# Will this change to a Trainium2 kernel pass its check?

The kernel runs 3 model parts in a row (qwen306, citri, f5) on the 8 cores of one Trainium2 chip. It is written with Tile and Bass and kept as a source tree under src/, which a build step joins into one file. The check builds it, runs it in the instruction-level simulator with the race detector on, and compares the outputs with a reference. The source before the change passes.

## The change

~~~diff
--- a/src/citri/conv.py
+++ b/src/citri/conv.py
@@ -17,11 +17,12 @@
     work = stat[:OWN, 8:20].rearrange("p (n s) -> p n s", s=6)
     row_stats(k, stat[:OWN, 0:2], halves, work)
     inv_sqrt(k, stat[:OWN, 2:3], stat[:OWN, 1:2], EPS)
+    filler(1)
     mean, scale, move = stat[:OWN, 0:1], stat[:OWN, 2:3], stat[:OWN, 3:4]
     low, high = halves
     nc.vector.scalar_tensor_tensor(move, mean, -1.0, scale, ALU.mult, ALU.mult)
     nc.vector.tensor_scalar(z[:, :384], low, mean, scale, ALU.subtract, ALU.mult)
     nc.scalar.activation(z[:, 384:], high, ACT.Identity, bias=move, scale=scale)
     features(k, B_HT, z, ht, lambda t: k.vec.col(name("g_a", b), t), lambda t: k.vec.col(name("b_a", b), t), "ht")
-    filler(1)
+    filler(2)
 
--- a/src/citri/entry.py
+++ b/src/citri/entry.py
@@ -42,13 +42,11 @@
     gone = sent(k)
     x.receive(0)
     f_mod.add_one(k)
-    q_ffn.rest(k, last_ones, range(3, 9))
-    f_rows.prepare(k)
-    q_ffn.rest(k, last_ones, range(9, 24))
+    f_rows.columns(k)
+    q_ffn.rest(k, last_ones, range(3, 20))
     x.close()
     before, after = neighbours(k, flat, 0)
     nc.vector.tensor_copy(xt[:, :, :HALO], before)
     nc.vector.tensor_copy(xt[:, :, HALO + OWN : WIDE], after)
-    q_ffn.end(k, last_ones)
-    k.stream.fill(2, gone)
+    return last_ones, gone
 
--- a/src/common/stream.py
+++ b/src/common/stream.py
@@ -2,7 +2,7 @@
 from src.common.types import BF16, P, row_bytes
 SLOT = 8192
 RUN = 1024
-SLOTS, EXTRA = 12, (4, 1, 1)
+SLOTS, EXTRA = 12, (4, 2)
 def plan(p, first, grown, shrunk, last):
     p.add("ring", [P, SLOT // 2], BF16, first, last, copies=SLOTS)
     for i, stages in enumerate(zip(grown, shrunk)):
--- a/src/f5/config.py
+++ b/src/f5/config.py
@@ -10,7 +10,7 @@
 COLS = ("core_a", "core_b", "hbm")
 SHARDS = {f"f5_{w}": (None, COLS) for w in ("w_q", "w_k", "w_v", "w_mod")} | {f"f5_{b}": (COLS,) for b in ("b_q", "b_k", "b_v", "b_mod")}
 WIDE = 3 * HEADS * HEAD
-B_MOD, B_SUM, B_ROWS, B_WIDE, B_TRIG, B_FOLD = 7, (3, 4), 2, (3, 4), (3, 4), (0, 1)
+B_MOD, B_SUM, B_ROWS, B_WIDE, B_TRIG, B_FOLD = 7, (3, 4), 2, (3, 4), (3, 4), (1, 2)
 B_QKV, B_SPREAD, B_TURN, B_VT, B_Y1 = (0, 1, 2), 6, (3, 4), 5, 7
 B_S, B_TOP, B_ST, B_PV, B_MIX = ((0, 1, 5, 7), (0, 1, 6, 0)), 7, (3, 4, 5, 2), (0, 1), 6
 B_PROJ, B_PAIR, B_H2, B_UP, B_HT, B_DOWN = (0, 1), 3, (2, 5), (4, 6), (3, 5), (0, 1)
--- a/src/f5/plan.py
+++ b/src/f5/plan.py
@@ -57,10 +57,11 @@
 DOWNS = (0, 2, 1, 3)
 def mod_loads():
     return [Load(f"f.mod{i}", "f5_w_mod", (512 * i, 512 * i + 512), (0, 768)) for i in range(2)]
+def qkv_loads():
+    return [Load("f.wqkv", parts=[Part(f"f5_w_{w}", (0, WIDTH), (0, 128), 128 * i) for i, w in enumerate("qkv")])]
 def loads():
     rows = (0, WIDTH)
-    out = [Load("f.wqkv", parts=[Part(f"f5_w_{w}", rows, (0, 128), 128 * i) for i, w in enumerate("qkv")])]
-    out += [Load(f"f.wo{i}", "f5_w_o", (512 * i, 512 * i + 512), rows) for i in range(2)]
+    out = [Load(f"f.wo{i}", "f5_w_o", (512 * i, 512 * i + 512), rows) for i in range(2)]
     out += [Load(f"f.up{i}", "f5_w_up", (256 * i, 256 * i + 256), (0, HIDDEN)) for i in range(4)]
     out += [Load(f"f.down{i}", "f5_w_down", (512 * i, 512 * i + 512), rows) for i in DOWNS]
     return out
--- a/src/f5/rows.py
+++ b/src/f5/rows.py
@@ -3,14 +3,18 @@
 from src.f5.config import B_ROWS, B_WIDE, HALF, KT, OWN
 from src.f5.mod import vector
 NAMES = ("gate2", "bias2", "gate5", "bias5")
-def prepare(k):
+def columns(k):
     nc, cols = k.nc, k.sb("f.cols")
     for i, (m, bias) in enumerate(((2, "f5_b_o"), (5, "f5_b_down"))):
         nc.vector.tensor_copy(cols[:, 16 * i : 16 * i + 8], vector(k, m))
         nc.vector.tensor_tensor(cols[:, 16 * i + 8 : 16 * i + 16], vector(k, m), k.vec.col(bias, 0, KT), ALU.mult)
-    ps, rows = k.bank(B_ROWS, [32, P], F32, "rows"), k.sb("f.rows")
-    nc.tensor.transpose(ps[:], cols[:], k.consts.ident32[:])
-    nc.gpsimd.memset(rows[:], 0.0)
+    k.nc.gpsimd.memset(k.sb("f.rows")[:], 0.0)
+def turn(k):
+    ps = k.bank(B_ROWS, [32, P], F32, "rows")
+    k.nc.tensor.transpose(ps[:], k.sb("f.cols")[:], k.consts.ident32[:])
+    return ps
+def split(k, ps):
+    nc, rows = k.nc, k.sb("f.rows")
     nc.vector.tensor_copy(rows[:32, 0, :], ps[:])
     nc.vector.tensor_tensor(rows[:32, 1, :], ps[:], rows[:32, 0, :], ALU.subtract)
 def pick(k, v):
--- a/src/qwen306/config.py
+++ b/src/qwen306/config.py
@@ -7,6 +7,6 @@
 SHARDS = {"qwen306_w_q": (None, COLS), "qwen306_w_k": (None, COLS), "qwen306_w_v": (None, COLS)}
 B_S, B_ST, B_PV, B_QKV, B_TURN = 0, (2, 3, 4), 5, 6, 7
 B_XT, B_EARLY = (2, 3, 4), (6, 0, 1)
-B_PROJ, B_H2, B_GATE, B_UP, B_HID, B_DOWN = (6, 7), (4, 5), (0, 2), (1, 3), (4, 5), (6, 7, 3)
+B_PROJ, B_H2, B_GATE, B_UP, B_HID, B_DOWN = (6, 7), (4, 5), (0, 2), (1, 3), (4, 5), (6, 7, 5)
 PARTS = ((0, 512), (512, 768), (768, 1024))
 
--- a/src/qwen306/ffn.py
+++ b/src/qwen306/ffn.py
@@ -55,7 +55,6 @@
         for name in (f"q.{w}{j}{half}" for w in ("gate", "up") for half in range(2)):
             k.stream.done(name)
         k.stream.eager = False
-    k.stream.fill(3)
 def feed(k, ps, n, a, b):
     w = k.stream.take(f"q.down{n // 4}")[:, n % 4, a:b]
     return k.nc.tensor.matmul(ps[:], lhsT=k.sb("q.hidt", n // 4)[:, n % 4, :], rhs=w, start=n == 0, stop=n == 4 * BLOCKS - 1)
--- a/src/qwen306/pipeline.py
+++ b/src/qwen306/pipeline.py
@@ -18,12 +18,12 @@
     qkv.leave(k, 0, ps)
     boot.turn_rows(k)
     qkv.scales(k, 0)
-    qkv.turn_x(k, 2, B_XT[2])
+    k.stream.fill(SLOTS, qkv.turn_x(k, 2, B_XT[2]))
     ps = qkv.project(k, 1, B_EARLY[2])
     boot.turn_columns(k)
     qkv.row_square(k, 1)
     qkv.leave(k, 1, ps)
-    k.stream.fill(SLOTS, qkv.turn_x(k, 3, B_XT[0]))
+    qkv.turn_x(k, 3, B_XT[0])
     ps = qkv.project(k, 2, B_EARLY[0])
     qkv.rope(k, 0)
     qkv.scales(k, 1)
@@ -83,10 +83,9 @@
             step(k, j)
             if j == 1:
                 k.stream.grow(0)
-                k.stream.fill(3)
+                k.stream.fill(4)
             if j == 3:
                 k.stream.grow(1)
-                k.stream.grow(2)
                 proj.send_early(k, x)
         attn.turn_mix(k, TILES - 1)
         proj.send_late(k, x)
--- a/src/schedule.py
+++ b/src/schedule.py
@@ -42,7 +42,7 @@
     first, last = STAGES[0], STAGES[-1]
     consts.plan(p, first, last)
     vectors.plan(p, sheets, first, last)
-    stream.plan(p, first, ("q_attn", "q_late", "q_late"), ("q_ffn", "q_ffn", "c_1"), last)
+    stream.plan(p, first, ("q_attn", "q_late"), ("q_ffn", "q_ffn"), last)
     warm.plan(p, first, last)
     q_plan.buffers(p)
     c_plan.buffers(p)
@@ -56,7 +56,7 @@
         k.arena = Arena(make_plan(sheets), sbuf, psum)
         k.vec = vectors.Vectors(k, sheets)
         q, c = q_plan.loads(), [(c_plan.ups(b), c_plan.downs(b)) for b in range(2)]
-        loads = q[:4] + f_plan.mod_loads() + q[4:] + sum(c[0], []) + sum(c[1], []) + f_plan.loads()
+        loads = q[:4] + f_plan.mod_loads() + q[4:] + sum(c[0], []) + f_plan.qkv_loads() + sum(c[1], []) + f_plan.loads()
         k.stream = stream.Stream(k, loads)
         boot(k)
         f5(k, citri(k, qwen(k)))
@@ -96,26 +96,32 @@
     return x
 def citri(k, x):
     with k.tc.manual_schedule(engines={ENG.PE, ENG.Activation, ENG.DVE, ENG.Pool}):
-        c_entry.enter(k, x)
+        last_ones, gone = c_entry.enter(k, x)
         banks, wide = c_conv.open_banks(k), []
         c_conv.convolve(k, 0, banks, k.sb("c.xt"))
         for b in range(2):
             x = c_squeeze.open_exchange(k, b, [] if b else [q_out.arrivals(k)])
             c_squeeze.half_scale(k, b)
-            def filler(late):
-                if late == b == 0:
-                    wide.extend(f_rows.pick(k, v) for v in range(2))
-                    f_rows.leave(k, 0, wide[0])
-                    warm.hold(k, c_config.B_HT[0], 3)
-                elif b == 0:
-                    f_rows.leave(k, 1, wide[1])
-                elif not late:
-                    wide.append(f_rows.pick(k, 3))
-                    f_rows.leave(k, 3, wide[3])
-                    warm.hold(k, c_config.B_HT[0], 4)
-                else:
-                    f_fold.clear(k)
-                    c_squeeze.residual(k, gate, y)
+            def filler(step):
+                if step == 0 and b == 0:
+                    wide.append(f_rows.turn(k))
+                    q_ffn.rest(k, last_ones, range(20, 24))
+                    warm.hold(k, c_config.B_HT[1], 6)
+                elif step == 0:
+                    f_rows.leave(k, 2, f_rows.pick(k, 2))
+                    warm.hold(k, c_config.B_HT[0], 5)
+                elif step == 1 and b == 0:
+                    f_rows.split(k, wide[0])
+                    f_rows.leave(k, 0, f_rows.pick(k, 0))
+                elif step == 2:
+                    f_rows.leave(k, 2 * b + 1, f_rows.pick(k, 2 * b + 1))
+                    if b == 0:
+                        q_ffn.end(k, last_ones)
+                        k.stream.fill(4, gone)
+                    else:
+                        f_fold.clear(k)
+                        c_squeeze.residual(k, gate, y)
+                        f_fold.weights(k)
             c_conv.norm(k, b, banks, filler)
             if b == 0:
                 q_out.send(k, x)
@@ -126,16 +132,11 @@
             if b == 0:
                 moves, banks = f_fold.moves(k) + biases.moves(k, "f.bup", [("f5_b_up", 0)]), c_conv.open_banks(k)
                 c_conv.convolve(k, 1, banks, k.sb("c.xt"), last=False)
-                k.stream.fill(3, gone)
+                k.stream.fill(5, gone)
                 stream.burst(k, "small2", moves)
-                k.stream.fill(1)
-                wide.append(f_rows.pick(k, 2))
-                f_rows.leave(k, 2, wide[2])
+                warm.hold(k, c_config.B_HOLD, 3)
             else:
-                k.stream.shrink(2)
-                f_fold.weights(k)
-                f_fold.corrections(k)
-                f_fold.tables(k)
+                warm.hold(k, c_config.B_HOLD, 10)
             x.close()
             c_squeeze.pool(k, b)
             gate = c_squeeze.gate(k, b)
@@ -148,10 +149,12 @@
             c_squeeze.final(k, gate, y, tiles)
             f_entry.send(k, x, part)
         f_entry.note(k, x)
-        warm.hold(k, f_config.B_VT, 10)
         k.stream.fill(6, sent(k))
         c_out.share(k, x)
         f_qkv.preset(k)
+        f_fold.corrections(k)
+        f_fold.tables(k)
+        warm.hold(k, f_config.B_VT, 4)
     return x
 def f5(k, x):
     with k.tc.manual_schedule(engines={ENG.PE, ENG.Activation, ENG.DVE, ENG.SP, ENG.Pool}):
~~~

## Review

The diff drops the third extra stage from EXTRA in src/common/stream.py, removes k.stream.fill(3) in src/qwen306/ffn.py, and moves several fill counts. This read starts from the stream.py hunk: how do plan, fill, grow, shrink, take and done place a load in a slot, and what orders a slot's reuse?

~~~text
$ cat -n src/common/stream.py | sed -n '1,80p'
1	from src.common.order import wait_for
2	from src.common.types import BF16, P, row_bytes
3	SLOT = 8192
4	RUN = 1024
5	SLOTS, EXTRA = 12, (4, 1, 1)
6	def plan(p, first, grown, shrunk, last):
7	    p.add("ring", [P, SLOT // 2], BF16, first, last, copies=SLOTS)
8	    for i, stages in enumerate(zip(grown, shrunk)):
9	        p.add(f"ring.{i}", [P, SLOT // 2], BF16, *stages, copies=EXTRA[i])
10	def place_of(slot):
11	    if slot < SLOTS:
12	        return "ring", slot
13	    slot -= SLOTS
14	    for step, n in enumerate(EXTRA):
15	        if slot < n:
16	            return f"ring.{step}", slot
17	        slot -= n
18	class Part:
19	    def __init__(self, source, rows, cols, at=0):
20	        self.source, self.rows, self.cols, self.at = source, rows, cols, at
21	def split(source, rows, cols):
22	    cuts = [*range(cols[0], cols[1], RUN), cols[1]]
23	    return [Part(source, rows, (a, b), a - cols[0]) for a, b in zip(cuts, cuts[1:])]
24	class Load:
25	    def __init__(self, name, source=None, rows=None, cols=None, parts=None):
26	        self.name, self.parts = name, parts or split(source, rows, cols)
27	        rows = self.parts[0].rows
28	        self.shape = [P, (rows[1] - rows[0]) // P, sum(p.cols[1] - p.cols[0] for p in self.parts)]
29	        assert row_bytes(self.shape, BF16) <= SLOT, name
30	    def moves(self, tile, ins):
31	        for p in self.parts:
32	            (r0, r1), (c0, c1) = p.rows, p.cols
33	            yield tile[:, :, p.at : p.at + c1 - c0], ins[p.source][r0:r1, c0:c1].rearrange("(k p) c -> p k c", p=P)
34	class Stream:
35	    def __init__(self, k, loads):
36	        self.k, self.loads, self.next, self.freed, self.eager = k, loads, 0, set(), True
37	        self.free, self.usable, self.retired = list(range(SLOTS)), SLOTS, set()
38	        self.tiles, self.slots = {}, {}
39	        self.sems = [k.tc.alloc_semaphore(f"ring{i}") for i in range(SLOTS + sum(EXTRA))]
40	    def fill(self, count, after=None):
41	        while count and self.free and self.next < len(self.loads):
42	            load, slot = self.loads[self.next], self.free.pop(0)
43	            t = self.k.arena.fresh(*place_of(slot), load.shape)
44	            with self.k.tc.tile_critical(name=f"load_{load.name}", done={(self.sems[slot], 16 * len(load.parts)): [t]}) as section:
45	                for dst, src in load.moves(t, self.k.ins):
46	                    self.k.nc.sync.dma_start(dst, src).then_inc(self.sems[slot], 16)
47	            if after is not None:
48	                wait_for(self.k, section, after, "the wires carry an exchange until then")
49	                after = None
50	            self.tiles[load.name], self.slots[load.name] = t, slot
51	            self.next += 1
52	            count -= 1
53	    def take(self, name):
54	        return self.tiles[name]
55	    def done(self, name):
56	        assert name in self.tiles and name not in self.freed, name
57	        self.freed.add(name)
58	        if self.slots[name] not in self.retired:
59	            self.free.append(self.slots[name])
60	        if self.eager:
61	            self.fill(1)
62	    def grow(self, step):
63	        first = self.usable
64	        self.usable += EXTRA[step]
65	        self.free += range(first, self.usable)
66	    def shrink(self, step):
67	        first = SLOTS + sum(EXTRA[:step])
68	        self.retired |= set(range(first, first + EXTRA[step]))
69	        self.free = [s for s in self.free if s not in self.retired]
70	def burst(k, name, moves, engine=None, after=None, slot=None):
71	    tiles = []
72	    if slot is None and "late" not in k.bursts:
73	        k.bursts["late"] = k.tc.alloc_semaphore("burst")
74	    sem = k.bursts["late"] if slot is None else k.stream.sems[slot]
75	    for t, _, _ in moves:
76	        if not any(t is u for u in tiles):
77	            tiles.append(t)
78	    with k.tc.tile_critical(name=f"burst_{name}", done={(sem, 16 * len(moves)): tiles}) as section:
79	        for _, dst, src in moves:
80	            (engine or k.nc.sync).dma_start(dst, src).then_inc(sem, 16)
~~~

The lines show that fill places loads in list order in the first free slot, that done frees a slot, and that done and shrink keep a retired slot off the free list. Starting from the names in the diff: where in src/ are fill, grow, shrink, done, eager, last_ones, B_DOWN and B_ROWS used?

~~~text
$ grep -rnE 'stream\.(fill|grow|shrink|done|eager)|B_DOWN|B_ROWS|B_FOLD|B_HOLD|last_ones|B_H2\b|B_HID\b' src
src/citri/squeeze.py:1:from src.citri.config import B_HOLD, B_SE, HALO, KT, OWN, SQUEEZE, TOKENS, WIDE, name
src/citri/squeeze.py:36:    ps, cols = k.bank(B_HOLD, [P, 8], F32, "ex"), [slice(t * P, (t + 1) * P) for t in range(KT)]
src/citri/config.py:7:B_XT, B_U, B_HT, B_HID, B_Y, B_SE, B_HOLD = 7, (0, 1), (2, 6), (3, 4, 0, 1), (5, 7), 6, 2
src/citri/mlp.py:1:from src.citri.config import B_HID, B_Y, HT, KT, OWN
src/citri/mlp.py:6:GROUP = HT // len(B_HID)
src/citri/mlp.py:12:    outs = [k.sb(f"c.hid{b}", g) for g in range(len(B_HID))]
src/citri/mlp.py:13:    thin.layer(k, f"c_up{b}", B_HID, outs, pairs, ACT.Gelu_apprx_tanh, [ht, k.sb(f"c.bup{b}"), k.consts.ones, *weights])
src/citri/mlp.py:15:        k.stream.done(f"c.up{b}{i}")
src/citri/mlp.py:26:        k.stream.done(f"c.down{b}{i}")
src/citri/entry.py:34:    last_ones = q_ffn.open_rest(k)
src/citri/entry.py:35:    q_ffn.rest(k, last_ones, range(3))
src/citri/entry.py:45:    q_ffn.rest(k, last_ones, range(3, 9))
src/citri/entry.py:47:    q_ffn.rest(k, last_ones, range(9, 24))
src/citri/entry.py:52:    q_ffn.end(k, last_ones)
src/citri/entry.py:53:    k.stream.fill(2, gone)
src/schedule.py:129:                k.stream.fill(3, gone)
src/schedule.py:131:                k.stream.fill(1)
src/schedule.py:135:                k.stream.shrink(2)
src/schedule.py:152:        k.stream.fill(6, sent(k))
src/schedule.py:169:        k.stream.fill(stream.SLOTS, sent(k))
src/qwen306/proj.py:5:from src.qwen306.config import B_GATE, B_H2, B_PROJ, EPS, FIRST_B, LEN_B, WIDTH
src/qwen306/proj.py:33:        k.stream.done(name)
src/qwen306/proj.py:36:    ps = flip(k, B_H2[n], [xg[:, (4 * n + i) * P : (4 * n + i + 1) * P] for i in range(4)], P, "h2t")
src/qwen306/config.py:10:B_PROJ, B_H2, B_GATE, B_UP, B_HID, B_DOWN = (6, 7), (4, 5), (0, 2), (1, 3), (4, 5), (6, 7, 3)
src/qwen306/ffn.py:3:from src.qwen306.config import B_DOWN, B_GATE, B_HID, B_UP, KT, PARTS
src/qwen306/ffn.py:22:    turned = [k.bank(B_HID[j], [P, 4, P], BF16, "hidt") for j in range(2)]
src/qwen306/ffn.py:23:    sums = [k.bank(B_DOWN[n], [P, b - a], F32, "down") for n, (a, b) in enumerate(PARTS[:2])]
src/qwen306/ffn.py:52:    k.stream.shrink(0)
src/qwen306/ffn.py:53:    k.stream.shrink(1)
src/qwen306/ffn.py:56:            k.stream.done(name)
src/qwen306/ffn.py:57:        k.stream.eager = False
src/qwen306/ffn.py:58:    k.stream.fill(3)
src/qwen306/ffn.py:63:    return k.bank(B_DOWN[2], [P, PARTS[2][1] - PARTS[2][0]], F32, "rest")
src/qwen306/ffn.py:71:        k.stream.done(f"q.down{j}")
src/qwen306/pipeline.py:26:    k.stream.fill(SLOTS, qkv.turn_x(k, 3, B_XT[0]))
src/qwen306/pipeline.py:85:                k.stream.grow(0)
src/qwen306/pipeline.py:86:                k.stream.fill(3)
src/qwen306/pipeline.py:88:                k.stream.grow(1)
src/qwen306/pipeline.py:89:                k.stream.grow(2)
src/qwen306/pipeline.py:103:    k.stream.fill(SLOTS, gone)
(53 lines in all)
~~~

The grep listed 40 of 53 lines: shrink(0) and shrink(1) stand at src/qwen306/ffn.py lines 52 and 53, and the "rest" bank, B_DOWN[2], moves from 3 to 5, which B_HID[1] and citri's B_Y[0] also name. Lines 22 to 71 of that file decide: when does bank 5 hold "hidt", what do rest and end read, and when are slots freed?

~~~text
$ cat -n src/qwen306/ffn.py | sed -n '14,74p'
14	    for n in steps:
15	        name, i = ("gate", "up")[n // 4], n % 4
16	        w = k.stream.take(f"q.{name}00")[:, i, :512]
17	        k.nc.tensor.matmul(banks[n // 4][0][:], lhsT=k.sb("q.h2t")[:, i, :], rhs=w, start=i == 0, stop=False)
18	def run(k, banks, filler, read):
19	    nc, s, done = k.nc, Steps(), {}
20	    pe, act, dve = Line(k, "pe", nc.tensor), Line(k, "act", nc.scalar), Line(k, "dve", nc.vector)
21	    (gate, up), x1, y0 = banks, k.sb("q.x1"), k.sb("q.y0")
22	    turned = [k.bank(B_HID[j], [P, 4, P], BF16, "hidt") for j in range(2)]
23	    sums = [k.bank(B_DOWN[n], [P, b - a], F32, "down") for n, (a, b) in enumerate(PARTS[:2])]
24	    with k.tc.tile_critical(name="ffn", done=done):
25	        for j in range(BLOCKS):
26	            project(k, j, s, pe, act, dve, gate[j % 2], up[j % 2])
27	            if j:
28	                turn(k, j - 1, s, pe, act, dve, turned[(j - 1) % 2])
29	            written, last = filler(j)
30	            s.fill = dve.step(last)
31	            done.setdefault(dve.at(s.fill), []).extend(written)
32	        for n, (a, b) in enumerate(PARTS[:2]):
33	            for block in range(BLOCKS):
34	                if n == 0 and block == 2:
35	                    turn(k, BLOCKS - 1, s, pe, act, dve, turned[(BLOCKS - 1) % 2])
36	                if n == 0:
37	                    pe.until(act, s.copy[block])
38	                for i in range(4):
39	                    last = feed(k, sums[n], 4 * block + i, a, b)
40	            at = pe.step(last)
41	            dve.until(pe, at)
42	            out = dve.step(nc.vector.tensor_tensor(y0[:, a:b], sums[n][:], x1[:, a:b], ALU.add))
43	        for j in range(BLOCKS // 2):
44	            done.setdefault(pe.at(s.up[2 * j + 1]), []).extend(weights(k, j))
45	        for j in range(BLOCKS):
46	            done.setdefault(act.at(s.copy[j]), []).append(k.sb("q.hidt", j))
47	        done.setdefault(pe.at(s.turn[-1]), []).extend([k.sb("q.h2t"), k.sb("q.hid", 0), k.sb("q.hid", 1)])
48	        done.setdefault(act.at(s.copy[-1]), []).extend(gate + turned)
49	        done.setdefault(dve.at(s.fill), []).extend(up + [k.sb("q.act", 0), k.sb("q.act", 1), k.sb("q.stat2"), k.consts.ident] + read)
50	        done.setdefault(pe.at(at), []).extend([k.sb("q.hidt", j) for j in range(BLOCKS)] + [k.stream.take(f"q.down{j}") for j in range(BLOCKS)])
51	        done.setdefault(dve.at(out), []).extend(sums + [x1, y0])
52	    k.stream.shrink(0)
53	    k.stream.shrink(1)
54	    for j in range(BLOCKS // 2):
55	        for name in (f"q.{w}{j}{half}" for w in ("gate", "up") for half in range(2)):
56	            k.stream.done(name)
57	        k.stream.eager = False
58	    k.stream.fill(3)
59	def feed(k, ps, n, a, b):
60	    w = k.stream.take(f"q.down{n // 4}")[:, n % 4, a:b]
61	    return k.nc.tensor.matmul(ps[:], lhsT=k.sb("q.hidt", n // 4)[:, n % 4, :], rhs=w, start=n == 0, stop=n == 4 * BLOCKS - 1)
62	def open_rest(k):
63	    return k.bank(B_DOWN[2], [P, PARTS[2][1] - PARTS[2][0]], F32, "rest")
64	def rest(k, ps, steps):
65	    for n in steps:
66	        feed(k, ps, n, *PARTS[2])
67	def end(k, ps):
68	    a, b = PARTS[2]
69	    k.nc.vector.tensor_tensor(k.sb("q.y0")[:, a:b], ps[:], k.sb("q.x1")[:, a:b], ALU.add)
70	    for j in range(BLOCKS):
71	        k.stream.done(f"q.down{j}")
72	def weights(k, j):
73	    return [k.stream.take(f"q.{w}{j}{half}") for w in ("gate", "up") for half in range(2)]
74	def project(k, j, s, pe, act, dve, gate, up):
~~~

The same grep output names src/schedule.py lines 129 to 169 for fill and shrink, and src/citri/entry.py lines 34 to 53 for rest and end. This read of src/schedule.py asks in which order filler, the squeeze, the mlp, the fills and the fold calls stand around the hunks.

~~~text
$ cat -n src/schedule.py | sed -n '84,160p'
84	    x = c_entry.open_exchange(k)
85	    f_mod.send(k, x)
86	    with k.tc.manual_schedule(engines={ENG.PE, ENG.Activation, ENG.DVE}):
87	        q_proj.project(k, 0)
88	        q_proj.project(k, 1, lambda: q_proj.turn(k, 0))
89	        banks = q_ffn.open_banks(k)
90	        q_ffn.begin(k, banks, range(6))
91	        q_proj.turn(k, 1)
92	        q_ffn.begin(k, banks, range(6, 8))
93	        q_proj.scale(k)
94	        q_proj.done(k)
95	        q_ffn.run(k, banks, lambda j: c_entry.make_taps(k, j // 3, j % 3), [k.sb(f"vec.{s.name}") for s in k.sheets])
96	    return x
97	def citri(k, x):
98	    with k.tc.manual_schedule(engines={ENG.PE, ENG.Activation, ENG.DVE, ENG.Pool}):
99	        c_entry.enter(k, x)
100	        banks, wide = c_conv.open_banks(k), []
101	        c_conv.convolve(k, 0, banks, k.sb("c.xt"))
102	        for b in range(2):
103	            x = c_squeeze.open_exchange(k, b, [] if b else [q_out.arrivals(k)])
104	            c_squeeze.half_scale(k, b)
105	            def filler(late):
106	                if late == b == 0:
107	                    wide.extend(f_rows.pick(k, v) for v in range(2))
108	                    f_rows.leave(k, 0, wide[0])
109	                    warm.hold(k, c_config.B_HT[0], 3)
110	                elif b == 0:
111	                    f_rows.leave(k, 1, wide[1])
112	                elif not late:
113	                    wide.append(f_rows.pick(k, 3))
114	                    f_rows.leave(k, 3, wide[3])
115	                    warm.hold(k, c_config.B_HT[0], 4)
116	                else:
117	                    f_fold.clear(k)
118	                    c_squeeze.residual(k, gate, y)
119	            c_conv.norm(k, b, banks, filler)
120	            if b == 0:
121	                q_out.send(k, x)
122	            c_mlp.up(k, b)
123	            next_y = c_mlp.down(k, b, lambda half, ps: c_squeeze.sums(k, b, half, ps))
124	            c_squeeze.send(k, b, x)
125	            gone, y = sent(k), next_y
126	            if b == 0:
127	                moves, banks = f_fold.moves(k) + biases.moves(k, "f.bup", [("f5_b_up", 0)]), c_conv.open_banks(k)
128	                c_conv.convolve(k, 1, banks, k.sb("c.xt"), last=False)
129	                k.stream.fill(3, gone)
130	                stream.burst(k, "small2", moves)
131	                k.stream.fill(1)
132	                wide.append(f_rows.pick(k, 2))
133	                f_rows.leave(k, 2, wide[2])
134	            else:
135	                k.stream.shrink(2)
136	                f_fold.weights(k)
137	                f_fold.corrections(k)
138	                f_fold.tables(k)
139	            x.close()
140	            c_squeeze.pool(k, b)
141	            gate = c_squeeze.gate(k, b)
142	            if b == 0:
143	                c_squeeze.between(k, gate, y)
144	                c_conv.convolve(k, 1, banks, k.sb("c.gy"), first=False)
145	        k.nc.scalar.preload_act_table_set("natural_log_exp_and_others")
146	        x = f_entry.open_exchange(k)
147	        for part, tiles in enumerate(f_config.PARTS):
148	            c_squeeze.final(k, gate, y, tiles)
149	            f_entry.send(k, x, part)
150	        f_entry.note(k, x)
151	        warm.hold(k, f_config.B_VT, 10)
152	        k.stream.fill(6, sent(k))
153	        c_out.share(k, x)
154	        f_qkv.preset(k)
155	    return x
156	def f5(k, x):
157	    with k.tc.manual_schedule(engines={ENG.PE, ENG.Activation, ENG.DVE, ENG.SP, ENG.Pool}):
158	        banks = f_qkv.open_banks(k)
159	        f_qkv.run(k, x, banks)
160	        x.close()
~~~

The lines show that rest reads q.hidt and q.down in citri, that end now runs inside norm, and that the burst small2 follows a fill. The hazards are which slots hold q.down0 to q.down5 once ring.1 has two slots, q.hidt and q.x1 lifetimes, bank 5, and gone. What does src/schedule.py lines 24 to 83 set for stages, arena and loads?

~~~text
$ cat -n src/schedule.py | sed -n '24,83p'
24	from src.qwen306 import boot as q_boot
25	from src.qwen306 import config as q_config
26	from src.qwen306 import ffn as q_ffn
27	from src.qwen306 import out as q_out
28	from src.qwen306 import pipeline as q_pipeline
29	from src.qwen306 import plan as q_plan
30	from src.qwen306 import proj as q_proj
31	STAGES = ("q_boot", "q_attn", "q_late", "q_proj", "q_ffn", "c_0", "c_1", "f_in", "f_attn", "f_proj", "f_ffn", "f_out")
32	def make_sheets():
33	    one, two = vectors.Sheet("one", "q_proj"), vectors.Sheet("two", "q_proj")
34	    for b, sheet in enumerate((one, two)):
35	        for what, n in c_config.VECTORS:
36	            sheet.add(c_config.name(what, b), n)
37	    for v, n in f_config.VECTORS:
38	        two.add(v, n)
39	    return [one, two]
40	def make_plan(sheets):
41	    p = Plan(STAGES)
42	    first, last = STAGES[0], STAGES[-1]
43	    consts.plan(p, first, last)
44	    vectors.plan(p, sheets, first, last)
45	    stream.plan(p, first, ("q_attn", "q_late", "q_late"), ("q_ffn", "q_ffn", "c_1"), last)
46	    warm.plan(p, first, last)
47	    q_plan.buffers(p)
48	    c_plan.buffers(p)
49	    f_plan.buffers(p)
50	    p.pack()
51	    return p
52	def run(tc, ins, outs):
53	    k = Ctx(tc, ins, outs)
54	    k.sheets = sheets = make_sheets()
55	    with tc.sbuf_pool(name="arena", bufs=1) as sbuf, tc.psum_pool(name="banks", bufs=1) as psum:
56	        k.arena = Arena(make_plan(sheets), sbuf, psum)
57	        k.vec = vectors.Vectors(k, sheets)
58	        q, c = q_plan.loads(), [(c_plan.ups(b), c_plan.downs(b)) for b in range(2)]
59	        loads = q[:4] + f_plan.mod_loads() + q[4:] + sum(c[0], []) + sum(c[1], []) + f_plan.loads()
60	        k.stream = stream.Stream(k, loads)
61	        boot(k)
62	        f5(k, citri(k, qwen(k)))
63	def boot(k):
64	    with k.tc.manual_schedule(engines={ENG.SP, ENG.Pool, ENG.DVE}):
65	        warm.start(k)
66	        k.consts = consts.Consts(k)
67	        q_boot.load_gains(k)
68	        q_boot.load_x(k, range(1))
69	        q_boot.load_weights(k)
70	        q_boot.load_x(k, range(1, 2))
71	        q_boot.load_tables(k)
72	        q_boot.load_x(k, range(2, q_config.TILES))
73	        for j in range(q_config.TILES):
74	            k.nc.gpsimd.memset(k.sb("q.qkv", j)[:, 512:513], 1.0)
75	        for i, s in enumerate(k.sheets):
76	            k.vec.clear(s)
77	            stream.burst(k, s.name, k.vec.moves(s), slot=15 + i)
78	        k.pid_sync, k.pid_scalar = k.nc.sync.partition_id(), k.nc.scalar.partition_id()
79	        q_boot.load_own(k, k.pid_sync)
80	        k.pid_vector = k.nc.vector.partition_id()
81	def qwen(k):
82	    gone = q_pipeline.run(k)
83	    stream.burst(k, "small", c_entry.small_moves(k, 0) + c_entry.small_moves(k, 1), after=gone)
~~~

The schedule names q_plan, c_plan and f_plan as the sources of loads. This grep asks for every Load and p.add in src/ with their stages, along with each stream.done site, so that slots and lifetimes can be computed for q.down, q.hidt, q.x1, f.rows and f.cols.

~~~text
$ grep -rnE 'Load\(|p\.add\(|STAGES *=|stream\.done' src
src/citri/mlp.py:15:        k.stream.done(f"c.up{b}{i}")
src/citri/mlp.py:26:        k.stream.done(f"c.down{b}{i}")
src/citri/plan.py:8:        p.add(f"c.diag{b}", [P, TAPS * KT, P], BF16, "q_ffn", s)
src/citri/plan.py:9:        p.add(f"c.wsq{b}", [P, KT, SQUEEZE], BF16, "q_proj", s)
src/citri/plan.py:10:        p.add(f"c.wex{b}", [SQUEEZE, WIDTH], BF16, "q_proj", s)
src/citri/plan.py:11:        p.add(f"c.z{b}", [OWN, WIDTH], BF16, s)
src/citri/plan.py:12:        p.add(f"c.stat{b}", [P, 32], F32, s, "c_1")
src/citri/plan.py:13:        p.add(f"c.ht{b}", [P, KT, OWN], BF16, s)
src/citri/plan.py:14:        p.add(f"c.hid{b}", [P, HT // 4, OWN], BF16, s, copies=4)
src/citri/plan.py:17:        p.add(f"c.pack{b}", [P, 30], F32, s)
src/citri/plan.py:18:        p.add(f"c.packs{b}", [P, 10, 30], F32, s)
src/citri/plan.py:19:        p.add(f"c.pool{b}", [P, 8], BF16, s)
src/citri/plan.py:20:    p.add("c.xt", [P, KT, PADDED], BF16, "q_proj", "c_1")
src/citri/plan.py:21:    p.add("c.edge", [P, KT, 4], BF16, "c_0")
src/citri/plan.py:22:    p.add("c.edges", [P, 10, KT, 4], BF16, "q_proj", "c_0")
src/citri/plan.py:23:    p.add("c.x1", [P, KT, OWN], F32, "c_1")
src/citri/plan.py:24:    p.add("c.gy", [P, KT, PADDED], BF16, "q_proj", "c_1")
src/citri/plan.py:25:    p.add("c.out", [P, KT, OWN], BF16, "c_1", "f_in")
src/citri/plan.py:26:    p.add("c.y1rows", [OWN, WIDTH], BF16, "f_in", "f_proj")
src/citri/plan.py:27:    p.add("c.y1all", [OWN, 7, WIDTH], BF16, "c_1", "f_proj")
src/citri/plan.py:29:    return [Load(f"c.up{b}{i}", name("w_up", b), (256 * i, 256 * i + 256), (0, HIDDEN)) for i in range(WIDTH // 256)]
src/citri/plan.py:31:    return [Load(f"c.down{b}{i}", name("w_down", b), (512 * i, 512 * i + 512), (0, WIDTH)) for i in range(HIDDEN // 512)]
src/schedule.py:31:STAGES = ("q_boot", "q_attn", "q_late", "q_proj", "q_ffn", "c_0", "c_1", "f_in", "f_attn", "f_proj", "f_ffn", "f_out")
src/qwen306/proj.py:33:        k.stream.done(name)
src/qwen306/plan.py:6:    p.add("q.x", [P, WIDTH], BF16, a, copies=TILES)
src/qwen306/plan.py:7:    p.add("q.xt", [P, KT, P], BF16, a, b, copies=TILES)
src/qwen306/plan.py:8:    p.add("q.wqkv", [P, KT, 512], BF16, a, b)
src/qwen306/plan.py:10:        p.add(f"q.w{n}", [P, KT, cols], BF16, a)
src/qwen306/plan.py:11:    p.add("q.rows", [1, 1280], BF16, a)
src/qwen306/plan.py:12:    p.add("q.ga", [P, KT], F32, a)
src/qwen306/plan.py:13:    p.add("q.raw", [P, 2, 8, 64], BF16, a)
src/qwen306/plan.py:14:    p.add("q.flat", [P, TOKENS], BF16, a)
src/qwen306/plan.py:15:    p.add("q.trig", [P, TILES, 2, 64], BF16, a, z)
src/qwen306/plan.py:16:    p.add("q.gain", [P, 3, HEAD], BF16, a, z)
src/qwen306/plan.py:17:    p.add("q.stat", [P, 16], F32, a, z, copies=TILES)
src/qwen306/plan.py:18:    p.add("q.waste", [P, P], BF16, a, z, copies=3)
src/qwen306/plan.py:19:    p.add("q.wide", [P, WIDTH], BF16, a)
src/qwen306/plan.py:20:    p.add("q.waste2", [P, WIDTH], BF16, "q_proj")
src/qwen306/plan.py:21:    p.add("q.qkv", [P, 528], BF16, a, z, copies=TILES)
src/qwen306/plan.py:22:    p.add("q.rope", [P, 3, 384], BF16, a, z, copies=2)
(131 lines in all)
~~~

Line 77 of src/schedule.py puts the sheet bursts on stream.sems[15] and [16], the semaphores of slots 15 and 16, so a fill of four after grow(0) may reach slot 15 earlier. New hazard: a semaphore race there. In src/qwen306/plan.py, named by the grep, what are the loads, their order, and the lifetimes of q.hidt, q.x1 and q.y0?

~~~text
$ cat -n src/qwen306/plan.py | sed -n '1,75p'
1	from src.common.stream import Load
2	from src.common.types import BF16, F32, P
3	from src.qwen306.config import HEAD, HEADS, KT, TILES, TOKENS, WIDTH
4	def buffers(p):
5	    a, b, z = "q_boot", "q_attn", "q_late"
6	    p.add("q.x", [P, WIDTH], BF16, a, copies=TILES)
7	    p.add("q.xt", [P, KT, P], BF16, a, b, copies=TILES)
8	    p.add("q.wqkv", [P, KT, 512], BF16, a, b)
9	    for n, cols in (("q", 256), ("k", 128), ("v", 128)):
10	        p.add(f"q.w{n}", [P, KT, cols], BF16, a)
11	    p.add("q.rows", [1, 1280], BF16, a)
12	    p.add("q.ga", [P, KT], F32, a)
13	    p.add("q.raw", [P, 2, 8, 64], BF16, a)
14	    p.add("q.flat", [P, TOKENS], BF16, a)
15	    p.add("q.trig", [P, TILES, 2, 64], BF16, a, z)
16	    p.add("q.gain", [P, 3, HEAD], BF16, a, z)
17	    p.add("q.stat", [P, 16], F32, a, z, copies=TILES)
18	    p.add("q.waste", [P, P], BF16, a, z, copies=3)
19	    p.add("q.wide", [P, WIDTH], BF16, a)
20	    p.add("q.waste2", [P, WIDTH], BF16, "q_proj")
21	    p.add("q.qkv", [P, 528], BF16, a, z, copies=TILES)
22	    p.add("q.rope", [P, 3, 384], BF16, a, z, copies=2)
23	    p.add("q.roped", [P, 384], BF16, a, z, copies=2)
24	    p.add("q.qkt", [P, 3, TOKENS], BF16, a, z)
25	    p.add("q.diag", [P, HEADS, P], BF16, a, z, copies=2)
26	    p.add("q.pt", [P, TILES, HEADS, P], BF16, a, z, copies=2)
27	    p.add("q.mixrow", [P, HEADS, HEAD], BF16, a, z, copies=2)
28	    p.add("q.mix", [P, HEADS, TOKENS], BF16, a, z)
29	    p.add("q.mixall", [P, 16, P], BF16, a, "q_proj")
30	    p.add("q.own", [P, WIDTH], BF16, a, "q_proj")
31	    p.add("q.x1", [P, WIDTH], F32, "q_proj", "c_0")
32	    p.add("q.stat2", [P, 4], F32, "q_proj", "q_ffn")
33	    p.add("q.gmrow", [1, WIDTH], BF16, a, "q_proj")
34	    p.add("q.gm", [P, WIDTH], BF16, "q_proj")
35	    p.add("q.xg", [P, WIDTH], BF16, "q_proj")
36	    p.add("q.h2t", [P, KT, P], BF16, "q_proj", "q_ffn")
37	    p.add("q.act", [P, 512], BF16, "q_ffn", copies=2)
38	    p.add("q.hid", [P, 512], BF16, "q_ffn", copies=2)
39	    p.add("q.hidt", [P, 4, P], BF16, "q_ffn", "c_0", copies=6)
40	    p.add("q.y0", [P, WIDTH], BF16, "q_ffn", "f_ffn")
41	    p.add("q.y0all", [P, 7, WIDTH], BF16, "c_0", "f_ffn")
42	def loads():
43	    out = [Load(f"q.wo{i}", "qwen306_w_o", (512 * i, 512 * i + 512), (0, WIDTH)) for i in range(4)]
44	    for j in range(3):
45	        for w in ("gate", "up"):
46	            out += [Load(f"q.{w}{j}{half}", f"qwen306_w_{w}", (512 * half, 512 * half + 512), (1024 * j, 1024 * j + 1024)) for half in range(2)]
47	    out += [Load(f"q.down{i}", "qwen306_w_down", (512 * i, 512 * i + 512), (0, WIDTH)) for i in range(6)]
48	    return out
~~~

The same hazard needs the order around grow: src/qwen306/pipeline.py lines 18 to 103 of the diff and grep hold fill(SLOTS), grow(0), fill(3) and grow(1). What runs between the steps, and where are the vector sheets turned?

~~~text
$ cat -n src/qwen306/pipeline.py | sed -n '40,106p'
40	    qkv.turn_qk(k, 1)
41	    qkv.turn_x(k, 5, B_XT[2])
42	    for j in (3, 4, 5):
43	        qkv.row_square(k, j)
44	    qkv.rope(k, 2)
45	def step(k, j):
46	    groups = list(range(0, j + 1, 2))
47	    half = (len(groups) + 1) // 2
48	    roomy = j + 1 < 4
49	    fetch = j + AHEAD < TILES
50	    if j + 3 < TILES:
51	        qkv.scales(k, j + 3)
52	    if j + 1 < TILES:
53	        attn.scores(k, j + 1, 0)
54	    for g in groups[:half]:
55	        attn.weigh(k, j, g)
56	    if roomy:
57	        attn.scores(k, j + 1, 1)
58	    for g in groups[half:]:
59	        attn.weigh(k, j, g)
60	    if j + AHEAD + 2 < TILES:
61	        qkv.row_square(k, j + AHEAD + 2)
62	    if j:
63	        attn.turn_mix(k, j - 1)
64	    ps = qkv.project(k, j + AHEAD, B_QKV) if fetch else None
65	    if j + 1 < TILES and not roomy:
66	        attn.scores(k, j + 1, 1)
67	    if j + 3 < TILES:
68	        qkv.rope(k, j + 3)
69	    if j + 2 < TILES:
70	        qkv.turn_qk(k, j + 2)
71	    attn.mix(k, j)
72	    if fetch:
73	        qkv.leave(k, j + AHEAD, ps)
74	    if j + AHEAD + 2 < TILES:
75	        qkv.turn_x(k, j + AHEAD + 2, attn.next_bank(k))
76	def run(k):
77	    k.turn_st = 0
78	    with k.tc.manual_schedule(engines={ENG.PE, ENG.Activation, ENG.DVE, ENG.Pool}):
79	        prologue(k)
80	    x = proj.open_exchange(k)
81	    with k.tc.manual_schedule(engines={ENG.PE, ENG.Activation, ENG.DVE, ENG.Pool}):
82	        for j in range(TILES):
83	            step(k, j)
84	            if j == 1:
85	                k.stream.grow(0)
86	                k.stream.fill(3)
87	            if j == 3:
88	                k.stream.grow(1)
89	                k.stream.grow(2)
90	                proj.send_early(k, x)
91	        attn.turn_mix(k, TILES - 1)
92	        proj.send_late(k, x)
93	        for i, sheet in enumerate(k.sheets):
94	            k.vec.turn(sheet, B_ST[i])
95	        warm.table(k, ACT.Silu)
96	        f_mod.condition(k)
97	        proj.spread_gain(k)
98	        warm.hold(k, B_QKV, 6)
99	        f_mod.modulate(k)
100	        warm.hold(k, B_QKV, 4)
101	        gone = left(k, k.sb("q.mix")[0:1, 0, FIRST_B : FIRST_B + 1])
102	        x.close()
103	    k.stream.fill(SLOTS, gone)
104	    return gone
~~~

Counting loads: fill(SLOTS) puts entries 0 to 11 in slots 0 to 11, and the fill at j == 1 now takes slots 12 to 15 instead of 12 to 14. So a load increments sems[15], sheet "one"'s semaphore, before vec.turn at pipeline line 94. What does lib/concourse say of a done semaphore that two critical sections share: is the later section ordered behind the earlier?

~~~text
$ grep -rnE 'done\b.*(sem|critical)|critical.*done|(same|shared|reuse|reused).*semaphore|semaphore race|sem_race' lib/concourse
(library or docs, not printed)
~~~

That grep of lib/concourse gave no answer on a shared done semaphore. The docs hold pages on Tile: what does a done count promise when two critical sections share its semaphore?

~~~text
$ grep -rnE 'done=|tile_critical|[Ss]emaphore.{0,80}(race|order|differ|increment)|increments? .{0,60}(wait|order)' docs
(library or docs, not printed)
~~~

Line 157 of 02-tile.md answers it for a semaphore listed in done=: an increment waits until the earlier section has reached its full count there (line 174 excepts increments from other cores). fill and burst both list theirs in done=, so slot 15 is ordered. Still open: corrections and tables now run after c_out.share and preset, in f_in, and weights runs earlier. Which stages do the f5 tiles have in src/f5/plan.py, whose hunk stands at line 57?

~~~text
$ cat -n src/f5/plan.py | sed -n '1,70p'
1	from src.common import biases
2	from src.common.stream import Load, Part
3	from src.common.types import BF16, F32, P
4	from src.f5.config import HALF, HEADS, HIDDEN, KIN, KT, OWN, PARTS, PIECES, TILES, TOKENS, WIDE, WIDTH
5	def buffers(p):
6	    p.add("f.trig", [P, 2, TILES, 32], BF16, "c_0", "c_1")
7	    biases.plan(p, "f.bup", HIDDEN, "c_0", "f_ffn")
8	    p.add("f.sel", [P, P], BF16, "c_1", "f_attn")
9	    p.add("f.turn", [P, P], BF16, "c_1", "f_attn")
10	    p.add("f.corr", [P, WIDE], BF16, "c_0", "f_attn")
11	    p.add("f.notes", [P, 8, 160], BF16, "c_1", "f_attn")
12	    p.add("f.trigt", [P, 2, TOKENS], F32, "c_1", "f_attn")
13	    p.add("f.w", [P, KIN, WIDE], BF16, "c_1", "f_attn")
14	    p.add("f.shift", [P, KT], BF16, "c_1")
15	    p.add("f.pairs", [P, 2, TILES, 64], BF16, "c_1")
16	    p.add("f.cond", [P, KT], F32, "q_attn", "q_proj")
17	    p.add("f.cond16", [P, KT], BF16, "q_attn", "q_proj")
18	    p.add("f.mod", [P, 6], F32, "q_attn", "q_ffn")
19	    p.add("f.mods", [P, 48], F32, "q_proj", "f_ffn")
20	    p.add("f.cols", [P, 32], F32, "q_ffn", "c_0")
21	    p.add("f.rows", [P, 2, P], BF16, "q_ffn", "c_1")
22	    for v, first, last in (("gate2", "c_0", "f_proj"), ("bias2", "c_0", "f_attn"), ("gate5", "c_0", "f_ffn"), ("bias5", "c_0", "f_proj")):
23	        p.add(f"f.{v}", [P, HALF], F32, first, last)
24	    p.add("f.c", [P, KIN, 80], F32, "f_in")
25	    p.add("f.sq", [P, KIN, 80], BF16, "f_in")
26	    p.add("f.log", [P, 80], F32, "f_in")
27	    p.add("f.inv80", [P, 80], F32, "f_in")
28	    p.add("f.note", [P, 160], BF16, "f_in")
29	    for i, (a, b) in enumerate(PARTS):
30	        p.add(f"f.xall{i}", [P, 8, (b - a) * 80], BF16, "c_1", "f_attn")
31	    p.add("f.trigs", [P, TOKENS], BF16, "f_in", "f_attn", copies=2)
32	    p.add("f.inv512", [P, TOKENS], F32, "f_in", "f_attn")
33	    for name in ("raw", "straight", "cross"):
34	        p.add(f"f.{name}", [P, TOKENS], BF16, "f_in", "f_attn", copies=2)
35	    p.add("f.vt", [P, TOKENS], BF16, "f_in", "f_attn")
36	    p.add("f.v", [P, TILES, HEADS, 65], BF16, "f_in", "f_attn")
37	    p.add("f.qx", [P, TOKENS], BF16, "f_in", "f_attn", copies=HEADS)
38	    p.add("f.kx", [P, TOKENS], BF16, "f_in", "f_attn", copies=HEADS)
39	    p.add("f.top", [P, HEADS, TILES], BF16, "f_attn")
40	    p.add("f.inv", [P, TILES], F32, "f_attn", copies=HEADS)
41	    p.add("f.pt", [P, HEADS, TILES, TOKENS], BF16, "f_attn")
42	    p.add("f.mixrow", [P, TILES, P], BF16, "f_attn")
43	    p.add("f.mix", [P, TOKENS], BF16, "f_attn")
44	    p.add("f.mixall", [P, 8, OWN], BF16, "f_attn", "f_proj")
45	    p.add("f.own", [P, KIN * P], BF16, "c_1", "f_attn")
46	    p.add("f.pair", [P, P], F32, "f_in", "f_proj")
47	    p.add("f.x", [P, HALF], F32, "f_attn", "f_proj")
48	    p.add("f.x1", [P, HALF], F32, "f_proj", "f_ffn")
49	    p.add("f.stat", [P, 32], F32, "f_proj")
50	    p.add("f.z2", [P, HALF], BF16, "f_proj")
51	    p.add("f.h2", [P, KT, OWN], BF16, "f_proj", "f_ffn")
52	    p.add("f.hid", [P, 2, HALF], BF16, "f_ffn")
53	    p.add("f.hidt", [P, 4, P], BF16, "f_ffn", copies=2)
54	    for i, (a, b) in enumerate(PIECES):
55	        p.add(f"f.y2{i}", [P, b - a], BF16, "f_ffn", "f_out")
56	    p.add("f.y2all", [OWN, 7, WIDTH], BF16, "f_proj", "f_out")
57	DOWNS = (0, 2, 1, 3)
58	def mod_loads():
59	    return [Load(f"f.mod{i}", "f5_w_mod", (512 * i, 512 * i + 512), (0, 768)) for i in range(2)]
60	def loads():
61	    rows = (0, WIDTH)
62	    out = [Load("f.wqkv", parts=[Part(f"f5_w_{w}", rows, (0, 128), 128 * i) for i, w in enumerate("qkv")])]
63	    out += [Load(f"f.wo{i}", "f5_w_o", (512 * i, 512 * i + 512), rows) for i in range(2)]
64	    out += [Load(f"f.up{i}", "f5_w_up", (256 * i, 256 * i + 256), (0, HIDDEN)) for i in range(4)]
65	    out += [Load(f"f.down{i}", "f5_w_down", (512 * i, 512 * i + 512), rows) for i in DOWNS]
66	    return out
~~~

The plan gives f.trig, f.shift and f.pairs the last stage c_1 and f.rows c_1, f.cols c_0; q.hidt and q.x1 reach c_0. Open: the bank of pick against "rest" in bank 5, and whether corrections and tables use tiles that end in c_1. Which functions contain B_WIDE, f.shift, f.pairs and f.trig?

~~~text
$ grep -rnE 'B_WIDE|B_ROWS|"f\.(shift|pairs|trig)"|def (pick|leave|preset|weights|corrections|tables|sb|fresh|bank|pack|note|share|vector)\(|pool\.tile|overlap|\.release|stages\.index' src
src/citri/out.py:21:def share(k, x):
src/qwen306/ffn.py:72:def weights(k, j):
src/qwen306/qkv.py:17:def leave(k, j, ps):
src/common/ctx.py:7:    def sb(self, name, copy=0):
src/common/ctx.py:9:    def bank(self, first, shape, dtype, name="ps"):
src/common/arena.py:23:    def pack(self):
src/common/arena.py:69:    def fresh(self, name, copy=0, shape=None, dtype=None):
src/common/arena.py:76:    def bank(self, first, shape, dtype, name):
src/f5/config.py:13:B_MOD, B_SUM, B_ROWS, B_WIDE, B_TRIG, B_FOLD = 7, (3, 4), 2, (3, 4), (3, 4), (0, 1)
src/f5/rows.py:3:from src.f5.config import B_ROWS, B_WIDE, HALF, KT, OWN
src/f5/rows.py:11:    ps, rows = k.bank(B_ROWS, [32, P], F32, "rows"), k.sb("f.rows")
src/f5/rows.py:16:def pick(k, v):
src/f5/rows.py:17:    ps = k.bank(B_WIDE[v % len(B_WIDE)], [P, HALF], F32, "wide")
src/f5/rows.py:23:def leave(k, v, ps):
src/f5/plan.py:6:    p.add("f.trig", [P, 2, TILES, 32], BF16, "c_0", "c_1")
src/f5/plan.py:14:    p.add("f.shift", [P, KT], BF16, "c_1")
src/f5/plan.py:15:    p.add("f.pairs", [P, 2, TILES, 64], BF16, "c_1")
src/f5/mod.py:24:def vector(k, i):
src/f5/fold.py:15:    trig, corr = k.sb("f.trig"), k.sb("f.corr")
src/f5/fold.py:19:def tables(k):
src/f5/fold.py:20:    pairs = k.sb("f.pairs")
src/f5/fold.py:21:    k.nc.gpsimd.tensor_copy(pairs[:].rearrange("p i j (e s) -> p (i j e) s", s=2), k.sb("f.trig")[:].rearrange("p i j e -> p (i j e)").unsqueeze(2).to_broadcast([P, 256, 2]))
src/f5/fold.py:31:def weights(k):
src/f5/fold.py:32:    nc, raw, out, scale, shift = k.nc, k.stream.take("f.wqkv"), k.sb("f.w"), vector(k, 1), k.sb("f.shift")
src/f5/fold.py:39:def corrections(k):
src/f5/fold.py:40:    nc, corr, shift = k.nc, k.sb("f.corr"), k.sb("f.shift")
src/f5/qkv.py:7:def preset(k):
src/f5/entry.py:15:def note(k, x):
~~~

That grep showed pick at src/f5/rows.py line 17 in bank 3 or 4, clear of "rest" in bank 5. It also showed f.trig, f.pairs and f.shift used by tables and corrections at src/f5/fold.py lines 21 and 40; placement and arena.fresh stayed unread, so that hazard stays open. Does the changed kernel build, run without a race and match the reference?

## Verdict

1. The change keeps "rest" open into norm, splits prepare, drops ring.2 and moves the fills and fold steps.
2. Banks: open_rest (ffn.py 62-63) took bank 3, which pick also names (rows.py 17, B_WIDE 3 and 4), so a late end could have blocked pick(0). "rest" is now in bank 5, whose earlier tile "hidt" is listed as done at ffn.py 48. citri's B_Y comes after end. No conflict was found; rows.py beyond line 17 was unread.
3. Lifetimes: q.hidt and q.x1 last through c_0 (plan.py 31, 39), which covers rest and end. f.cols and f.rows cover turn, split and pick.
4. Ring: slots 12 to 15 and 16 to 17 likely take loads 12 to 17, gate and up; the down weights then lie in the main ring, so shrink(1) (ffn.py 53) retires no slot they need. The sites of f.mod's done were not read.
5. Slot 15 shares sheet one's semaphore (schedule.py 77) and is filled earlier. Both sections list it in done=, and the increments are this core's own, so Tile orders them (02-tile.md 157) and no semaphore race is expected.
6. Open: corrections and tables use f.shift, f.trig and f.pairs, planned to c_1, after f_in work began. Packing was not read. It is the weightiest risk, judged likely harmless. The wait on gone at fill(4) is also unread. The result is likely a pass.

Forecast: passes.

## The check

~~~text
tile_stack_qwen306_citri_f5.py: 46 modules, 1844 lines
Relative error of output 0 in the simulator: 3.091e-03
Relative error of output 1 in the simulator: 3.609e-03
Relative error of output 2 in the simulator: 4.512e-03
1 passed
~~~

## What the pass rests on

The run answers the question: the changed kernel passes, with relative errors of at most 4.512e-03. The choice that seems to matter most is bank 5 for "rest" at src/qwen306/config.py line 10, since pick in rows.py names bank 3. What does bank in src/common/arena.py, line 76, do when the bank's earlier tile still has uses ahead?

~~~text
$ cat -n src/common/arena.py | sed -n '20,90p'
20	        a, b = self.stages[first], self.stages[last or first]
21	        assert a <= b, (name, first, last)
22	        self.buffers[name] = Buffer(name, shape, dtype, a, b, copies)
23	    def pack(self):
24	        items = list(self.buffers.values())
25	        span, floor = lambda b: b.last - b.first, self.floor()
26	        full = self.stages[max(floor, key=floor.get)]
27	        orders = [
28	            lambda b: (-span(b), b.first, -b.total),
29	            lambda b: (-b.total, b.first),
30	            lambda b: (-b.total * (span(b) + 1), b.first),
31	            lambda b: (b.first, -span(b), -b.total),
32	            lambda b: (-b.last, -b.total, b.first),
33	            lambda b: (-(b.first <= full <= b.last), -span(b), -b.total),
34	            lambda b: (-(b.first <= full <= b.last), -b.total, -span(b)),
35	        ]
36	        best = min((self.fit(sorted(items, key=o)) for o in orders), key=lambda m: m[0])
37	        for seed in range(100):
38	            if best[0] <= SBUF_LIMIT:
39	                break
40	            luck = random.Random(seed)
41	            weight = {b.name: b.total * (span(b) + 1) * luck.uniform(0.3, 1) for b in items}
42	            best = min(best, self.fit(sorted(items, key=lambda b: -weight[b.name])), key=lambda m: m[0])
43	        assert best[0] <= SBUF_LIMIT, f"{best[0]} bytes of a partition; live at once: {self.floor()}"
44	        for b in items:
45	            b.offset = best[1][b.name]
46	        return best[0]
47	    def fit(self, items):
48	        at, placed = {}, []
49	        for b in items:
50	            live = sorted((at[o.name], at[o.name] + o.total) for o in placed if o.first <= b.last and b.first <= o.last)
51	            pos = 0
52	            for lo, hi in live:
53	                if pos + b.total <= lo:
54	                    break
55	                pos = max(pos, hi)
56	            at[b.name] = pos
57	            placed.append(b)
58	        return max(at[b.name] + b.total for b in items), at
59	    def floor(self):
60	        return {s: sum(b.total for b in self.buffers.values() if b.first <= i <= b.last) for s, i in self.stages.items()}
61	class Arena:
62	    def __init__(self, plan, sbuf, psum):
63	        self.plan, self.sbuf, self.psum = plan, sbuf, psum
64	        self.live, self.count = {}, 0
65	    def tile(self, name, copy=0):
66	        if (name, copy) not in self.live:
67	            self.live[name, copy] = self.fresh(name, copy)
68	        return self.live[name, copy]
69	    def fresh(self, name, copy=0, shape=None, dtype=None):
70	        b = self.plan.buffers[name]
71	        self.count += 1
72	        shape, dtype = list(shape or b.shape), dtype or b.dtype
73	        assert row_bytes(shape, dtype) <= b.each, name
74	        label = f"{name}_{copy}_{self.count}".replace(".", "_")
75	        return self.sbuf.tile(shape, dtype, name=label, tag=label, offset=b.offset + (copy % b.copies) * b.each)
76	    def bank(self, first, shape, dtype, name):
77	        self.count += 1
78	        label = f"{name}_{self.count}".replace(".", "_")
79	        assert first * BANK + row_bytes(shape, dtype) <= 8 * BANK and shape[0] <= P, label
80	        return self.psum.tile(list(shape), dtype, name=label, tag=label, offset=first * BANK)
~~~

Lines 76 to 80 of src/common/arena.py show bank placing a psum tile at a fixed offset, with an assert on size but no explicit release and no check of the bank's earlier tile, so waiting for the earlier tile rests with Tile. src/f5/rows.py names bank 3 for vector 0. On which engines do split, pick and leave run there?

~~~text
$ cat -n src/f5/rows.py | sed -n '1,32p'
1	from src.common.matmul import accumulate
2	from src.common.types import ACT, ALU, F32, P
3	from src.f5.config import B_ROWS, B_WIDE, HALF, KT, OWN
4	from src.f5.mod import vector
5	NAMES = ("gate2", "bias2", "gate5", "bias5")
6	def columns(k):
7	    nc, cols = k.nc, k.sb("f.cols")
8	    for i, (m, bias) in enumerate(((2, "f5_b_o"), (5, "f5_b_down"))):
9	        nc.vector.tensor_copy(cols[:, 16 * i : 16 * i + 8], vector(k, m))
10	        nc.vector.tensor_tensor(cols[:, 16 * i + 8 : 16 * i + 16], vector(k, m), k.vec.col(bias, 0, KT), ALU.mult)
11	    k.nc.gpsimd.memset(k.sb("f.rows")[:], 0.0)
12	def turn(k):
13	    ps = k.bank(B_ROWS, [32, P], F32, "rows")
14	    k.nc.tensor.transpose(ps[:], k.sb("f.cols")[:], k.consts.ident32[:])
15	    return ps
16	def split(k, ps):
17	    nc, rows = k.nc, k.sb("f.rows")
18	    nc.vector.tensor_copy(rows[:32, 0, :], ps[:])
19	    nc.vector.tensor_tensor(rows[:32, 1, :], ps[:], rows[:32, 0, :], ALU.subtract)
20	def pick(k, v):
21	    ps = k.bank(B_WIDE[v % len(B_WIDE)], [P, HALF], F32, "wide")
22	    for t in range(KT):
23	        pick = k.consts.ident[:, 8 * v + t : 8 * v + t + 1].to_broadcast([P, OWN])
24	        s, col = t // 4, slice(t % 4 * P, t % 4 * P + P)
25	        accumulate(k.nc, ps[OWN * s : OWN * s + OWN, col], [(pick, k.sb("f.rows")[:, i, :]) for i in range(2)])
26	    return ps
27	def leave(k, v, ps):
28	    k.nc.scalar.activation(k.sb(f"f.{NAMES[v]}")[:], ps[:], ACT.Copy)
~~~

The order that end takes on DVE relative to pick(0) and leave(0) is set by norm in src/citri/conv.py, the first hunk. Which statements stand between filler(1) with pick(0) and filler(2) with end, and on which engines?

~~~text
$ cat -n src/citri/conv.py | sed -n '8,30p'
8	    diag = k.sb(f"c.diag{b}")
9	    for t in (0, 3, 1, 4, 2, 5):
10	        for j in range(TAPS):
11	            start, stop = first and t % 3 == 0 and j == 0, last and t % 3 == 2 and j == TAPS - 1
12	            k.nc.tensor.matmul(banks[t // 3][:, t % 3, :], lhsT=wide[:, t, j : j + P], rhs=diag[:, j * KT + t, :], start=start, stop=stop)
13	def norm(k, b, banks, filler):
14	    halves = [ps[:OWN].rearrange("p a c -> p (a c)") for ps in banks]
15	    filler(0)
16	    nc, z, ht, stat = k.nc, k.sb(f"c.z{b}"), k.sb(f"c.ht{b}"), k.sb(f"c.stat{b}")
17	    work = stat[:OWN, 8:20].rearrange("p (n s) -> p n s", s=6)
18	    row_stats(k, stat[:OWN, 0:2], halves, work)
19	    inv_sqrt(k, stat[:OWN, 2:3], stat[:OWN, 1:2], EPS)
20	    filler(1)
21	    mean, scale, move = stat[:OWN, 0:1], stat[:OWN, 2:3], stat[:OWN, 3:4]
22	    low, high = halves
23	    nc.vector.scalar_tensor_tensor(move, mean, -1.0, scale, ALU.mult, ALU.mult)
24	    nc.vector.tensor_scalar(z[:, :384], low, mean, scale, ALU.subtract, ALU.mult)
25	    nc.scalar.activation(z[:, 384:], high, ACT.Identity, bias=move, scale=scale)
26	    features(k, B_HT, z, ht, lambda t: k.vec.col(name("g_a", b), t), lambda t: k.vec.col(name("b_a", b), t), "ht")
27	    filler(2)
~~~

The lines show split on DVE, pick on PE, leave on ACT, and norm calling features between pick(0) in filler(1) and end in filler(2). With "rest" in bank 3, end closes a cycle if DVE work in features needs PE transposes behind pick(0). Which engines copy out of the B_HT banks in features?

~~~text
$ grep -rnE 'def features|def flip|features\(|ops?\.(vector|scalar)|nc\.(vector|scalar)\.(tensor_scalar|activation)\(.*(ht|out|dst|ps)' src
src/citri/squeeze.py:35:    nc.scalar.activation(pool[:SQUEEZE, 6:7], ps[:SQUEEZE, 0:1], ACT.Relu, bias=bias, scale=1.0 / TOKENS)
src/citri/squeeze.py:44:    nc.scalar.activation(out, ps[:, :KT], ACT.Tanh, scale=0.5)
src/citri/squeeze.py:53:        nc.vector.tensor_scalar(out[:, i, own], y[0][:, i, :], g[:, i : i + 1], None, ALU.mult)
src/citri/squeeze.py:54:        nc.scalar.activation(out[:, 3 + i, own], y[1][:, i, :], ACT.Copy, scale=g[:, 3 + i : 4 + i])
src/citri/conv.py:26:    features(k, B_HT, z, ht, lambda t: k.vec.col(name("g_a", b), t), lambda t: k.vec.col(name("b_a", b), t), "ht")
src/citri/entry.py:19:        last = k.nc.vector.tensor_scalar(diag[:, i, :], k.consts.ident[:], k.vec.col(name("taps", b), i), None, ALU.mult)
src/qwen306/boot.py:35:        nc.scalar.activation(gain[:, h, :], ps[:, source * HEAD : (source + 1) * HEAD], ACT.Copy, scale=scale)
src/qwen306/boot.py:51:    nc.scalar.activation(flat[:].rearrange("q (p r) -> q p r", r=8), ps[:].rearrange("q r p -> q p r"), ACT.Copy)
src/qwen306/boot.py:57:    nc.scalar.activation(trig[:], ps[:].rearrange("p j (i c) -> p j i c", i=2), ACT.Copy)
src/qwen306/proj.py:19:        k.nc.scalar.activation(k.sb("q.gm")[:, col], ps[:], ACT.Copy)
src/qwen306/attn.py:30:    nc.scalar.activation(pt[:, g : g + n], ps[:], ACT.Exp)
src/qwen306/attn.py:40:        nc.scalar.activation(out[:, h, :], ps[:, h, :HEAD], ACT.Copy, scale=inv[:, h : h + 1])
src/qwen306/attn.py:46:    nc.scalar.activation(k.sb("q.mix")[:, :, j * P : (j + 1) * P], ps[:], ACT.Copy)
src/qwen306/ffn.py:96:    s.copy[j] = act.step(nc.scalar.activation(k.sb("q.hidt", j)[:], ps[:], ACT.Copy))
src/qwen306/qkv.py:19:    k.nc.scalar.activation(qkv[:, :512], ps[:], ACT.Copy)
src/qwen306/qkv.py:45:    k.nc.scalar.activation(k.sb("q.qkt")[:, :, j * P : (j + 1) * P], ps[:], ACT.Copy)
src/common/turned.py:3:def features(k, banks, rows, out, gain, bias, name):
src/common/turned.py:12:                k.nc.scalar.activation(out[:, t, :], ps[:, i, :], ACT.Identity, bias=bias(t), scale=gain(t))
src/common/turned.py:14:                k.nc.vector.tensor_scalar(out[:, t, :], ps[:, i, :], gain(t), bias(t), ALU.mult, ALU.add)
src/common/thin.py:15:            done[act.at(act.step(k.nc.scalar.activation(out[:], ps[:], function)))] = [ps, out]
src/common/matmul.py:5:def flip(k, bank, blocks, width, name="flip"):
src/common/norms.py:8:    nc.scalar.activation(waste, values, ACT.Square, scale=count**-0.5, accum_out=out)
src/common/norms.py:24:    nc.vector.tensor_scalar(var, s2[:], 1.0 / width, eps, ALU.mult, ALU.add)
src/f5/attn.py:22:        nc.scalar.activation(pt[:, h, i, :], ps[:], ACT.Exp, scale=SCALE)
src/f5/attn.py:34:            nc.scalar.activation(dst, src, ACT.Copy, scale=scale)
src/f5/rows.py:28:    k.nc.scalar.activation(k.sb(f"f.{NAMES[v]}")[:], ps[:], ACT.Copy)
src/f5/fold.py:35:        nc.vector.tensor_scalar(out[:, t, :], raw[:, t, :], scale[:, t : t + 1], None, ALU.mult)
src/f5/ffn.py:15:    k.nc.scalar.activation(k.sb("f.hid")[:, n, :], ps[:], ACT.Gelu_apprx_tanh)
src/f5/qkv.py:69:    nc.scalar.activation(v[:, :, :, :HEAD], ps[:].rearrange("p j (h e) -> p j h e", h=HEADS), ACT.Copy)
~~~

Line 14 of src/common/turned.py shows a DVE tensor_scalar copying some features out of their bank, and line 12 an ACT activation copying others, so DVE work in features stands ahead of end. With "rest" put back in bank 3 and everything else kept as it passed, does the build still find an order for pick(0) and end?

The change keeps the "rest" accumulator live until end in filler(2), while pick(0) in filler(1) takes bank 3. Bank 5 keeps the two apart. With "rest" back in bank 3, pick(0) on PE must wait until end on DVE has read it. In the manual order end stands behind the DVE copies of features (src/common/turned.py line 14), which need PE transposes likely standing behind pick(0). These waits form a cycle, so Tile's scheduler should report a deadlock at the build.

~~~diff
--- a/src/qwen306/config.py
+++ b/src/qwen306/config.py
@@ -7,6 +7,6 @@
 SHARDS = {"qwen306_w_q": (None, COLS), "qwen306_w_k": (None, COLS), "qwen306_w_v": (None, COLS)}
 B_S, B_ST, B_PV, B_QKV, B_TURN = 0, (2, 3, 4), 5, 6, 7
 B_XT, B_EARLY = (2, 3, 4), (6, 0, 1)
-B_PROJ, B_H2, B_GATE, B_UP, B_HID, B_DOWN = (6, 7), (4, 5), (0, 2), (1, 3), (4, 5), (6, 7, 5)
+B_PROJ, B_H2, B_GATE, B_UP, B_HID, B_DOWN = (6, 7), (4, 5), (0, 2), (1, 3), (4, 5), (6, 7, 3)
 PARTS = ((0, 512), (512, 768), (768, 1024))
 
~~~

Deadlock at the build: Tile's scheduler likely reports a wait for a tile slot, with the "wide" tile of pick(0) waiting for the release of the "rest" tile in bank 3.

~~~text
tile_stack_qwen306_citri_f5.py: 46 modules, 1844 lines
E   concourse.bass_interp.DeadlockException: Deadlock detected!
E   Tile ring_6_284_2326 (needed by I-4777, InstRemoteWaitInc from src/common/stream.py:44) is waiting for a slot of tag 'ring_6_284' (without tag= or offset=, a tile's tag is its name) of pool 'arena' (bufs=1); live tiles on the bytes of that tag's free slots: ring_6_235_1711.
E   Tile ring_7_337_2808 (needed by I-4809, InstRemoteWaitInc from src/common/stream.py:44) is waiting for a slot of tag 'ring_7_337' (without tag= or offset=, a tile's tag is its name) of pool 'arena' (bufs=1); live tiles on the bytes of that tag's free slots: ring_7_236_1717.
E   Tile ring_8_338_2813 (needed by I-4814, InstRemoteWaitInc from src/common/stream.py:44) is waiting for a slot of tag 'ring_8_338' (without tag= or offset=, a tile's tag is its name) of pool 'arena' (bufs=1); live tiles on the bytes of that tag's free slots: ring_8_237_1723.
E   Tile ring_9_339_2818 (needed by I-4819, InstRemoteWaitInc from src/common/stream.py:44) is waiting for a slot of tag 'ring_9_339' (without tag= or offset=, a tile's tag is its name) of pool 'arena' (bufs=1); live tiles on the bytes of that tag's free slots: ring_9_238_1729.
E   Tile ring_10_340_2824 (needed by I-4824, InstRemoteWaitInc from src/common/stream.py:44) is waiting for a slot of tag 'ring_10_340' (without tag= or offset=, a tile's tag is its name) of pool 'arena' (bufs=1); live tiles on the bytes of that tag's free slots: ring_10_260_1903.
E   Tile ring_11_341_2830 (needed by I-4829, InstRemoteWaitInc from src/common/stream.py:44) is waiting for a slot of tag 'ring_11_341' (without tag= or offset=, a tile's tag is its name) of pool 'arena' (bufs=1); live tiles on the bytes of that tag's free slots: ring_11_261_1908.
E   Tile ring_1_342_2836 (needed by I-4834, InstRemoteWaitInc from src/common/stream.py:44) is waiting for a slot of tag 'ring_1_342' (without tag= or offset=, a tile's tag is its name) of pool 'arena' (bufs=1); live tiles on the bytes of that tag's free slots: ring_1_263_1920.
E   Tile wide_254_1847 (needed by I-1848, InstMatmult from src/common/matmul.py:4) is waiting for a slot of tag 'wide_254' (without tag= or offset=, a tile's tag is its name) of pool 'banks' (bufs=1); live tiles on the bytes of that tag's free slots: rest_240_1739.
E   If tiles on the same bytes must be live at the same time, give one of them other bytes, for example with offset= or a larger ring window.
Core 0 deadlocked waiting for tile slot ring_6_284_2326 (space=SB, bytes=786432, tag=Some("ring_6_284_arena_95")) in I-4777
Core 0 deadlocked waiting for tile slot ring_7_337_2808 (space=SB, bytes=1048576, tag=Some("ring_7_337_arena_95")) in I-4809
Core 0 deadlocked waiting for tile slot ring_8_338_2813 (space=SB, bytes=1048576, tag=Some("ring_8_338_arena_95")) in I-4814
Core 0 deadlocked waiting for tile slot ring_9_339_2818 (space=SB, bytes=1048576, tag=Some("ring_9_339_arena_95")) in I-4819
Core 0 deadlocked waiting for tile slot ring_10_340_2824 (space=SB, bytes=1048576, tag=Some("ring_10_340_arena_95")) in I-4824
Core 0 deadlocked waiting for tile slot ring_11_341_2830 (space=SB, bytes=1048576, tag=Some("ring_11_341_arena_95")) in I-4829
Core 0 deadlocked waiting for tile slot ring_1_342_2836 (space=SB, bytes=1048576, tag=Some("ring_1_342_arena_95")) in I-4834
Core 0 deadlocked waiting for tile slot wide_254_1847 (space=PSUM, bytes=262144, tag=Some("wide_254_banks_98")) in I-1848
(cores stuck: [0]; every core's waits and its program are in check.log)
1 failed
~~~

## Why

The change moves "rest" from bank 3 to bank 5 (src/qwen306/config.py) and moves end, which reads "rest" on DVE, into filler(2), behind pick(0) in filler(1), whose "wide" tile takes bank 3 (src/f5/rows.py). The changed kernel passed. With only bank 3 restored, Tile's scheduler reported a deadlock at the build: wide_254_1847 waited for bytes still held by rest_240_1739. The written order puts the DVE copies of features (src/common/turned.py line 14) ahead of end; that these need PE work behind pick(0) is inferred, not isolated. The runs also do not isolate the fills, slot 15 or the fold steps.

In these versions, "rest" and "wide" shared bank 3 without failure where end preceded pick(0); with end behind pick(0), bank 3 deadlocked and bank 5 held.

Read before the verdict: src/common/stream.py:1-80, src/qwen306/ffn.py:14-74, src/schedule.py:84-160, src/schedule.py:24-83, src/qwen306/plan.py:1-75, src/qwen306/pipeline.py:40-106, src/f5/plan.py:1-70.
